# Will this change to a Trainium2 kernel pass its check?

The kernel runs 4 model parts in a row (aimv2, gmlpb, mamba370, rnnt) on the 8 cores of one Trainium2 chip. It is written with Tile and Bass and kept as a source tree under src/, which a build step joins into one file. The check builds it, runs it in the instruction-level simulator with the race detector on, and compares the outputs with a reference. The source before the change passes.

## The change

~~~diff
--- a/src/aimv2/attention.py
+++ b/src/aimv2/attention.py
@@ -95,6 +95,8 @@
         engines = ((nc.vector, k.dve), (nc.scalar, k.act))
         banks = k.bank[4:8]
         counts = [offset.product(k, i, bank) for i, bank in enumerate(banks)]
+        k.pe.hold(nc.sync, counts[3])
+        k.stream.issue("wzv")
         turned = [turn.copy(*at) for at in engines * 2]
         added = [offset.product_out(k, i, bank, counts[i], *engines[i % 2]) for i, bank in enumerate(banks)]
         for lane, c in turned[0:2]:
--- a/src/aimv2/dense.py
+++ b/src/aimv2/dense.py
@@ -13,8 +13,8 @@
     nc = k.nc
     with section(k, "aimv2_dense"):
         own, turn = Own(k), Turn(k)
+        k.stream.issue("wout0")
         rows = constants(k, k.io[0])
-        k.stream.issue("wout0")
         own.last_sums()
         own.sums(0)
         own.last_root()
@@ -51,7 +51,7 @@
         counts = [first_sums(k, 0, bank, cols=cols, late=(gate_up.GROUPS[-1][0], ready[-1])) for bank, cols in pieces]
         sums = gate_up.later(k, 0, (k.bank[1], k.bank[2]))
         ready = dense_in.norm_in(k, [(lambda i=i, p=p: first_out(k, 0, *p, counts[i]), p[1]) for i, p in enumerate(pieces)], k.bank[4])
-        k.stream.issue("down11")
+        k.stream.issue("down10")
         nc.scalar.preload_act_table_set(GELU)
         left = gate_up.later_out(k, 0, (k.bank[1], k.bank[2]), sums)
         k.io[0].hold(nc.tensor, rows)
@@ -66,6 +66,8 @@
         banks = [k.bank[b] for b in (3, 6, 7)]
         k.act.hold(nc.tensor, done[0])
         counts = dense_in.first_half(k, banks)
+        k.pe.hold(nc.sync, counts[-1])
+        k.stream.issue("down11")
         k.act.hold(nc.tensor, done[2])
         turn.tiles(k.bank[0:2], 2)
         sums = gate_up.later(k, 1, (k.bank[2], k.bank[4]))
--- a/src/common/outputs.py
+++ b/src/common/outputs.py
@@ -27,7 +27,7 @@
         return gather(k, ("y1_all", 768, 512, _tokens(k["y1"], ABC)), ("y0_all", 768, 1024, _tokens(k["y0_0"], ABC)))
 def store_early(k, y1, y0):
     mark = k.nc.dram_tensor("mark", [1, 16], BF16)
-    with k.tc.issue_after(k.nc.sync.dma_start(out=mark[:, :], in_=k["recv5_1"][0:1, 0, 0:16]).ins):
+    with k.tc.issue_after(k.nc.sync.dma_start(out=mark[:, :], in_=k["recvb_1"][0:1, 0, 0, 0:16]).ins):
         store(k, k.outs[1], y1[:])
         store(k, k.outs[0][0:768, :], y0[:])
 def late(k, after):
--- a/src/mamba370/own.py
+++ b/src/mamba370/own.py
@@ -18,29 +18,28 @@
     view, c = flip(k, bank, k["y1"][0:AB, :], AB, 4)
     k.pe.hold(k.nc.scalar, c)
     return k.act(k.nc.scalar.copy(k["y1T"][:], view))
-def gains(k, tiles, engine, lane):
-    k.stream.ready(engine, *sorted({f"mwo{t // 8}" for t in tiles}))
-    for t in tiles:
-        w, g = k[f"mwo{t // 8}"][:, t % 8], column(k, "mamba370_g_o", 16)[:, t:t + 1]
-        last = engine.activation(w, w, ACT.Copy, scale=g) if engine is k.nc.scalar else engine.tensor_scalar(w, w, g, None, ALU.mult)
-    return lane, lane(last)
-def squares(k):
-    nc, (m0, m1) = k.nc, (k[f"recv5_{f}"] for f in range(2))
-    first = k.act(nc.scalar.activation(k["sq"][:, 0], m0[:], ACT.Square))
-    return first, k.dve(nc.vector.tensor_tensor(k["sq"][:, 1], m1[:], m1[:], ALU.mult))
-def scale(k, squared, bank):
-    for f, lane in enumerate((k.act, k.dve)):
-        lane.hold(k.nc.tensor, squared[f])
+def gained(k):
+    nc, out = k.nc, []
+    for f in range(2):
+        m = k[f"recv5_{f}"]
+        c = k.dve(nc.vector.tensor_tensor(k["mg"][:, f], m[:], k["gfull"][:, f], ALU.mult))
+        out.append((c, k.act(nc.scalar.activation(k["sq"][:, f], m[:], ACT.Square))))
+    return out
+def scale(k, ready, bank):
+    for f in range(2):
+        k.act.hold(k.nc.tensor, ready[f][1])
         for c in range(CORES):
             last = mm(k, bank[:, 0:AB], k["ones"][:], k["sq"][:, f, c, :], f == c == 0, f == 1 and c == CORES - 1)
     return rstd(k, k["mrs"][:], bank[:, 0:AB], [(k.pe, k.pe(last))], 1 / INNER)
-def w_out(k, bank):
+def w_out(k, ready, bank):
     out = _tiles(bank)
+    k.stream.ready(k.nc.tensor, "mwo0", "mwo1")
     for f in range(2):
+        k.dve.hold(k.nc.tensor, ready[f][0])
         for c in range(CORES):
             for t in range(4):
                 tile = 2 * c + f
-                last = mm(k, out[:, t], k[f"mwo{tile // 8}"][:, tile % 8, 128 * t:128 * t + 128], k[f"recv5_{f}"][:, c, :], f == c == t == 0, f == 1 and c == 7)
+                last = mm(k, out[:, t], k[f"mwo{tile // 8}"][:, tile % 8, 128 * t:128 * t + 128], k["mg"][:, f, c, :], f == c == t == 0, f == 1 and c == 7)
         if f:
             k.pe(last)
         yield
--- a/src/mamba370/partial.py
+++ b/src/mamba370/partial.py
@@ -1,15 +1,19 @@
 from src.common.dims import ALU
 from src.common.vectors import column
-BANKS = ((3, "F0"), (6, "X3"), (4, "F1"), (1, "Uz1"))
+BANKS = ((3, "F0"), (0, "behind"), (2, "Uz0"), (7, "vd"))
 class Partial:
     def __init__(self, k, s):
         self.k, self.s = k, s
     def gain(self):
-        k, nc = self.k, self.k.nc
-        k.stream.ready(nc.vector, "mwos")
+        k, g = self.k, self.k.nc.gpsimd
+        self.s.need(g, "dt")
         for f in range(2):
-            last = nc.vector.tensor_scalar(k["mwos"][:, f], k["mwos"][:, f], column(k, "own_g_o", 2)[:, f:f + 1], None, ALU.mult)
-        self.s.mark("wo", k.dve, last)
+            cols = column(k, "mamba370_g_o", 16).rearrange("p (c f) -> p f c", f=2)[:, f]
+            g.tensor_copy(k["gfull"][:, f], cols.unsqueeze(2).to_broadcast([128, 8, 64]))
+        k.stream.ready(g, "mwos")
+        for f in range(2):
+            last = g.tensor_scalar(k["mwos"][:, f], k["mwos"][:, f], column(k, "own_g_o", 2)[:, f:f + 1], None, ALU.mult)
+        self.s.mark("wo", k.pool, last)
     def product(self, t):
         k, s, nc = self.k, self.s, self.k.nc
         number, reader = BANKS[t]
--- a/src/mamba370/plan.py
+++ b/src/mamba370/plan.py
@@ -40,6 +40,8 @@
     "sendb_1": (W + 2048, [128, CORES, 2, AB], BF16),
     "recvb_0": (RECV, [128, CORES, 2, AB], BF16),
     "recvb_1": (RECV + 2048, [128, CORES, 2, AB], BF16),
+    "gfull": (W + 20480, [128, 2, CORES, AB], BF16),
+    "mg": (W + 24576, [128, 2, CORES, AB], BF16),
     "sq": (W + 26624, [128, 2, CORES, AB], BF16),
     "y2": (W + 22528, [AB, DIM], BF16),
     "y1T": (W + 19712, [128, 4, AB], BF16),
--- a/src/mamba370/sequence.py
+++ b/src/mamba370/sequence.py
@@ -1,7 +1,6 @@
 from src.common.lanes import Steps
-from src.common.pe import warm
 from src.common.section import behind, finished, section
-from src.mamba370 import link, own, steps
+from src.mamba370 import link, steps
 from src.mamba370.mix import Mix
 from src.mamba370.partial import Partial
 from src.mamba370.project import Project, in_order
@@ -19,6 +18,7 @@
         rows = biases(k, k.io[0])
         p.dense("3", bank[1])
         steps.sizes(k, s, bank[7])
+        part.gain()
         p.evac("3", *dve)
         p.dense("2", bank[2])
         steps.logs(k, s, bank[7])
@@ -86,14 +86,12 @@
         mix.join(3)
         mix.product(3)
         mix.finish(1)
-        part.gain()
-        gained = [own.gains(k, tiles, *engine) for tiles, engine in ((range(0, 5), dve), (range(10, 14), act))]
         for t in range(4):
             part.product(t)
             part.out(t, *(act if t % 2 else dve))
-        gained += [own.gains(k, tiles, *engine) for tiles, engine in ((range(5, 10), dve), (range(14, 16), act))]
-        for h in range(2):
-            finished(k, f"mwo{h}", *gained)
+        for b, name in ((1, "Uz1"), (4, "F1"), (5, "X2"), (6, "X3")):
+            finished(k, f"bank{b}", s.at[name])
+        finished(k, ["dtap", "dskip"], s.at["K1"])
         finished(k, "pre", s.at["C0"])
         finished(k, "u", s.at["K1"])
         finished(k, [f"th{n}" for n in range(4)], s.at["Uz0"])
@@ -103,5 +101,4 @@
             finished(k, f"sendb_{f}", s.at[f"O{2 * f}"], s.at[f"O{2 * f + 1}"])
         k.stream.release("mwos", *s.at["Y3"])
         behind(k)
-        warm(k, k.bank[7], 1)
 
--- a/src/rnnt/last.py
+++ b/src/rnnt/last.py
@@ -14,10 +14,10 @@
         drive.biases(k, state)
         first_n = loop.early(k, state)
         padded = k.pool(nc.gpsimd.memset(k["trC"][:], 0.0))
-        squared = own.squares(k)
-        product = Feed(own.w_out(k, k.bank[2]))
+        gained = own.gained(k)
+        product = Feed(own.w_out(k, gained, k.bank[2]))
         product.take()
-        scale = own.scale(k, squared, k.bank[3])
+        scale = own.scale(k, gained, k.bank[3])
         product.drain()
         nc.scalar.preload_act_table_set(SIGMOID)
         ready = own.add(k, scale, k.bank[2], k.pe.n, "y2T0")
--- a/src/schedule.py
+++ b/src/schedule.py
@@ -11,7 +11,7 @@
 from src.rnnt.last import last
 from src.rnnt import loads as rnnt_loads
 LOADS = [*gmlpb_loads.POSITION, *aimv2_loads.FIRST, mamba_loads.W_IN[0], gmlpb_loads.W_OUT[0], *mamba_loads.W_IN[1:], *aimv2_loads.DOWN[0],
-         *gmlpb_loads.W_IN, *aimv2_loads.DOWN[1][:2], gmlpb_loads.W_OUT[1], aimv2_loads.DOWN[1][2], *mamba_loads.W_OUT, *rnnt_loads.GATES[2:],
+         *gmlpb_loads.W_IN, *aimv2_loads.DOWN[1][:2], gmlpb_loads.W_OUT[1], aimv2_loads.DOWN[1][2], mamba_loads.W_OUT[2], *mamba_loads.W_OUT[:2], *rnnt_loads.GATES[2:],
          *rnnt_loads.GATES[:2], *rnnt_loads.DENSE]
 SLOT = [*range(14), 1,
         0, 14, 2, 3,
@@ -19,7 +19,7 @@
         7, 0, 2,
         8, 9,
         10, 11,
-        13, 12, 0,
+        0, 13, 12,
         2, 7, 1, 14,
         10, 3, 4, 8, 0]
 def run(k):
~~~

## Review

The diff moves part.gain() early in src/mamba370/sequence.py, drops gains and warm, and adds finished calls. What does the unchanged sequence do in lines 1-80, and which banks and marks exist there?

~~~text
$ cat -n src/mamba370/sequence.py | sed -n '1,80p'
1	from src.common.lanes import Steps
2	from src.common.pe import warm
3	from src.common.section import behind, finished, section
4	from src.mamba370 import link, own, steps
5	from src.mamba370.mix import Mix
6	from src.mamba370.partial import Partial
7	from src.mamba370.project import Project, in_order
8	from src.rnnt.loads import biases
9	EXP = "exp_and_others"
10	def sequence(k):
11	    nc, bank = k.nc, k.bank
12	    act, dve = (nc.scalar, k.act), (nc.vector, k.dve)
13	    with section(k, "mamba_sequence"):
14	        s = Steps(k)
15	        p, mix, part = Project(k, s), Mix(k, s, bank[5:7]), Partial(k, s)
16	        in_order(k, s)
17	        s.need(nc.sync, "in4")
18	        k.stream.issue("rin1")
19	        rows = biases(k, k.io[0])
20	        p.dense("3", bank[1])
21	        steps.sizes(k, s, bank[7])
22	        p.evac("3", *dve)
23	        p.dense("2", bank[2])
24	        steps.logs(k, s, bank[7])
25	        nc.scalar.preload_act_table_set(EXP)
26	        p.dense("0", bank[0])
27	        p.evac("2", *dve)
28	        steps.softplus(k, s)
29	        steps.run(k, s, bank[7])
30	        p.dense("1", bank[1], "E3")
31	        p.evac("0", *act)
32	        steps.parts(k, s, bank[7])
33	        steps.rows(k, s, bank[7])
34	        p.evac("1", *act)
35	        p.conv("2", bank[3])
36	        steps.rows_out(k, s, bank[7])
37	        p.conv("3", bank[4])
38	        p.tanh("2")
39	        mix.spread(0)
40	        p.silu("2")
41	        mix.spread(1)
42	        p.tanh("3")
43	        mix.cut(0)
44	        p.conv("1", bank[3], "U2")
45	        p.silu("3")
46	        mix.near(0)
47	        mix.cut(1)
48	        p.conv("0", bank[4], "U3")
49	        p.tanh("1")
50	        mix.near(1)
51	        link.links(k, s, [bank[2], bank[0], bank[7]])
52	        p.silu("1")
53	        p.tanh("0")
54	        p.dense("z1", bank[1], "E1")
55	        link.diagonal(k, s)
56	        mix.far(0)
57	        p.silu("0")
58	        link.behind(k, s)
59	        mix.acc = bank[3:5]
60	        mix.spread(2)
61	        mix.skip(0, "U1")
62	        link.turn_values(k, s, bank[7], "behind")
63	        mix.far(1)
64	        mix.cut(2)
65	        mix.join(0)
66	        mix.spread(3)
67	        mix.skip(1, "U0")
68	        p.dense("z0", bank[2], "behind")
69	        k.stream.release("wf", k.pe, k.pe.n)
70	        p.tanh("z1")
71	        link.values(k, s, bank[7])
72	        mix.near(2)
73	        mix.product(0)
74	        mix.cut(3)
75	        mix.join(1)
76	        mix.far(2)
77	        mix.product(1)
78	        p.silu("z1")
79	        p.tanh("z0")
80	        mix.near(3)
~~~

Lines 1-80 show the body up to mix.near(3) but not the finished calls at the end. bank[7], bank[0] and bank[2] are used in the middle. What do lines 80 to 108 mark finished, for which banks and tensors?

~~~text
$ cat -n src/mamba370/sequence.py | sed -n '80,108p'
80	        mix.near(3)
81	        mix.join(2)
82	        mix.far(3)
83	        mix.product(2)
84	        p.silu("z0")
85	        mix.finish(0)
86	        mix.join(3)
87	        mix.product(3)
88	        mix.finish(1)
89	        part.gain()
90	        gained = [own.gains(k, tiles, *engine) for tiles, engine in ((range(0, 5), dve), (range(10, 14), act))]
91	        for t in range(4):
92	            part.product(t)
93	            part.out(t, *(act if t % 2 else dve))
94	        gained += [own.gains(k, tiles, *engine) for tiles, engine in ((range(5, 10), dve), (range(14, 16), act))]
95	        for h in range(2):
96	            finished(k, f"mwo{h}", *gained)
97	        finished(k, "pre", s.at["C0"])
98	        finished(k, "u", s.at["K1"])
99	        finished(k, [f"th{n}" for n in range(4)], s.at["Uz0"])
100	        finished(k, "bmd", (k.io[0], rows))
101	        for f in range(2):
102	            finished(k, f"send5_{f}", s.at[f"F{f}"])
103	            finished(k, f"sendb_{f}", s.at[f"O{2 * f}"], s.at[f"O{2 * f + 1}"])
104	        k.stream.release("mwos", *s.at["Y3"])
105	        behind(k)
106	        warm(k, k.bank[7], 1)
~~~

The diff changes BANKS and gain in src/mamba370/partial.py. How does product use the bank number and the named reader, what does out write, and is the gain waited for on the tensor engine?

~~~text
$ cat -n src/mamba370/partial.py | sed -n '1,45p'
1	from src.common.dims import ALU
2	from src.common.vectors import column
3	BANKS = ((3, "F0"), (6, "X3"), (4, "F1"), (1, "Uz1"))
4	class Partial:
5	    def __init__(self, k, s):
6	        self.k, self.s = k, s
7	    def gain(self):
8	        k, nc = self.k, self.k.nc
9	        k.stream.ready(nc.vector, "mwos")
10	        for f in range(2):
11	            last = nc.vector.tensor_scalar(k["mwos"][:, f], k["mwos"][:, f], column(k, "own_g_o", 2)[:, f:f + 1], None, ALU.mult)
12	        self.s.mark("wo", k.dve, last)
13	    def product(self, t):
14	        k, s, nc = self.k, self.s, self.k.nc
15	        number, reader = BANKS[t]
16	        s.need(nc.tensor, "wo", reader)
17	        for f in range(2):
18	            s.need(nc.tensor, f"F{f}")
19	            last = nc.tensor.matmul(k.bank[number][:], k["mwos"][:, f, 128 * t:128 * t + 128], k[f"send5_{f}"][:].rearrange("p c l -> p (c l)"), start=f == 0, stop=f == 1)
20	        s.mark(f"Y{t}", k.pe, last)
21	    def out(self, t, engine, lane):
22	        k, s = self.k, self.s
23	        s.need(engine, f"Y{t}")
24	        copy = engine.copy if engine is k.nc.scalar else engine.tensor_copy
25	        s.mark(f"O{t}", lane, copy(k[f"sendb_{t // 2}"][:, :, t % 2, :], k.bank[BANKS[t][0]][:].rearrange("p (c l) -> p c l", c=8)))
~~~

The lines show finished for pre, u, th, bmd, send5 and sendb, the final warm on bank[7], and product waiting for wo, its reader and F0 and F1. Which lines of src define warm, finished, behind and the stream's ready, issue and release, and where is warm used?

~~~text
$ grep -rnE 'warm\(|def (finished|behind|section|issue|ready|release|need|mark|hold|at|prepare)\b|BANKS|behind"|"vd"|"Uz0"|"dtap|"dskip|"gfull"|"mg"|"pre"|"y2"|"sq"|"mwo|"recv5_|mwo\{|recv5_\{' src
src/aimv2/down.py:34:def release(k, *pieces):
src/aimv2/dense.py:36:        def behind(g):
src/aimv2/attention.py:47:        warm(k, k.bank[7], 8)
src/aimv2/attention.py:105:        warm(k, k.bank[3], 7)
src/schedule.py:38:    exchange.send(k, *[(k[f"recv5_{f}"][:], k[f"send5_{f}"][:], "R p S l -> S p R l") for f in range(2)])
src/schedule.py:39:    arrived = k.nc.gpsimd.tensor_copy(k["ghalf"][0:1, 1:2], k["recv5_1"][0:1, 0, 0:1])
src/common/section.py:3:def section(k, name):
src/common/section.py:18:def finished(k, names, *at):
src/common/section.py:25:def behind(k):
src/common/outputs.py:30:    with k.tc.issue_after(k.nc.sync.dma_start(out=mark[:, :], in_=k["recv5_1"][0:1, 0, 0:16]).ins):
src/common/outputs.py:35:        y2, rest, y3 = gather(k, ("y2_all", 512, 1024, _tokens(k["y2"], AB)), ("y0_rest", 512, 1024, _last(k["y0_1"])), ("y3_all", 480, 512, _halves(k["y3"])))
src/common/stream.py:25:    def issue(self, upto):
src/common/stream.py:34:    def ready(self, engine, *names):
src/common/stream.py:38:    def release(self, name, lane, count, last=True):
src/common/lanes.py:12:    def hold(self, engine, count=None):
src/common/lanes.py:33:    def need(self, engine, *names):
src/common/lanes.py:37:    def mark(self, name, lane, inst):
src/common/pe.py:37:def warm(k, bank, n, columns=512):
src/gmlpb/dense_out.py:49:        last = warm(k, k.bank[4], 1, 64)
src/gmlpb/dense_out.py:50:        k.pool(nc.gpsimd.memset(k["pre"][:, :, 0:4], 0.0))
src/mamba370/mix.py:30:        s.need(k.nc.vector, f"X{h}", "diagonal", "behind", *([f"R{h - 2}"] if h > 1 else []))
src/mamba370/mix.py:35:        s.mark(f"K{f}", k.pe, k.nc.tensor.matmul(self.acc[f][:], k["dskip"][:, f, :], k["u"][:, f, :], start=True, stop=False, skip_group_check=True))
src/mamba370/mix.py:39:        s.need(nc.tensor, f"J{h}", "vd")
src/mamba370/mix.py:41:            last = nc.tensor.matmul(out[:, 128 * a:128 * a + 128], k["vd"][:, a, h, :], k[f"lt{i}"][:, 128 * a:128 * a + 128], start=False, stop=a == 3, skip_group_check=True)
src/mamba370/mix.py:44:                last = nc.tensor.matmul(out[:, 128 * a + 128:512], k["vd"][:, a, h, :], k[f"lt{i}"][:, BLOCKS + lo:BLOCKS + lo + cols], start=False, stop=False, skip_group_check=True)
src/mamba370/link.py:15:def behind(k, s):
src/mamba370/link.py:21:    s.mark("behind", k.act, last)
src/mamba370/link.py:33:    s.mark("vd", k.dve, nc.vector.tensor_tensor(k["vd"][:].rearrange("p r h e -> p (r h) e"), bank[:].bitcast(BF16).rearrange("p (g e) -> p g e", e=64), dt, ALU.mult))
src/mamba370/partial.py:3:BANKS = ((3, "F0"), (6, "X3"), (4, "F1"), (1, "Uz1"))
src/mamba370/partial.py:9:        k.stream.ready(nc.vector, "mwos")
src/mamba370/partial.py:11:            last = nc.vector.tensor_scalar(k["mwos"][:, f], k["mwos"][:, f], column(k, "own_g_o", 2)[:, f:f + 1], None, ALU.mult)
src/mamba370/partial.py:15:        number, reader = BANKS[t]
src/mamba370/partial.py:19:            last = nc.tensor.matmul(k.bank[number][:], k["mwos"][:, f, 128 * t:128 * t + 128], k[f"send5_{f}"][:].rearrange("p c l -> p (c l)"), start=f == 0, stop=f == 1)
src/mamba370/partial.py:25:        s.mark(f"O{t}", lane, copy(k[f"sendb_{t // 2}"][:, :, t % 2, :], k.bank[BANKS[t][0]][:].rearrange("p (c l) -> p c l", c=8)))
src/mamba370/project.py:29:        for out, src in zip(time(k["pre"][:, int(f), 4:516]), cores(self.bank[f][:])):
src/mamba370/project.py:36:            last = k.nc.tensor.matmul(bank[:], k["dtap"][:, 4 * n + j, :], k["pre"][:, n, 1 + j:513 + j], start=j == 0, stop=j == 3)
src/mamba370/sequence.py:62:        link.turn_values(k, s, bank[7], "behind")
src/mamba370/sequence.py:68:        p.dense("z0", bank[2], "behind")
src/mamba370/sequence.py:96:            finished(k, f"mwo{h}", *gained)
src/mamba370/sequence.py:97:        finished(k, "pre", s.at["C0"])
(67 lines in all)
~~~

The diff adds gfull at W + 20480 and mg at W + 24576 in src/mamba370/plan.py. Which other tensors of that plan lie on those bytes, and what sizes and bases do they have?

~~~text
$ cat -n src/mamba370/plan.py | sed -n '1,75p'
1	from src.common.arena import CONST, EXTRA, RECV
2	from src.common.arena import WORK as W
3	from src.common.dims import AB, BF16, CORES, F32
4	from src.mamba370.config import DIM, T
5	PLAN = {
6	    "dtap": (W + 41856, [128, 16, 128], BF16),
7	    "dskip": (W + 45952, [128, 2, 128], BF16),
8	    "hn": (W + 16896, [AB, 512], BF16),
9	    "mjunk": (W + 17920, [AB, 512], BF16),
10	    "send4": (W + 18944, [128, 4, AB], BF16),
11	    "mstats": (W + 64896, [128, 8], F32),
12	    "recv4": (RECV + 8704, [128, CORES, 4, AB], BF16),
13	    "mhT": (W + 20448, [128, 4, T], BF16),
14	    "pre": (W + 24544, [128, 4, 516], BF16),
15	    "u": (W + 28672, [128, 4, T], BF16),
16	    "zs": (W + 9728, [128, 2, T], BF16),
17	    **{n: (CONST + 2688 + 64 * i, [128, 4, 4], F32) for i, n in enumerate(("xb", "ab", "da", "runp"))},
18	    "parts": (CONST + 3744, [128, 4, 12], BF16),
19	    "runt": (CONST + 3840, [128, 4, 4], F32),
20	    "run3": (W + 47872, [12, T], BF16),
21	    "runc": (W + 51968, [128, 4, 4], F32),
22	    "dtc": (W + 52032, [128, 4, 4], F32),
23	    "vd": (W + 52096, [128, 4, 4, 64], BF16),
24	    "gt": (W + 54144, [128, 1280], BF16),
25	    "fd0": (W + 56704, [128, 1280], BF16),
26	    "fd1": (W + 16896, [128, 1280], BF16),
27	    "lt0": (W + 59264, [128, 1280], BF16),
28	    "lt1": (W + 61824, [128, 1280], BF16),
29	    "dg0": (W + 6144, [128, 4, 128], F32),
30	    "dg1": (W + 49920, [128, 4, 128], F32),
31	    "th0": (W, [128, T], BF16),
32	    "th1": (W + 1024, [128, T], BF16),
33	    "th2": (W + 2048, [128, T], BF16),
34	    "th3": (W + 3072, [128, T], BF16),
35	    "send5_0": (EXTRA + 6144, [128, CORES, AB], BF16),
36	    "send5_1": (EXTRA + 7168, [128, CORES, AB], BF16),
37	    "recv5_0": (RECV + 12800, [128, CORES, AB], BF16),
38	    "recv5_1": (RECV + 13824, [128, CORES, AB], BF16),
39	    "sendb_0": (W, [128, CORES, 2, AB], BF16),
40	    "sendb_1": (W + 2048, [128, CORES, 2, AB], BF16),
41	    "recvb_0": (RECV, [128, CORES, 2, AB], BF16),
42	    "recvb_1": (RECV + 2048, [128, CORES, 2, AB], BF16),
43	    "sq": (W + 26624, [128, 2, CORES, AB], BF16),
44	    "y2": (W + 22528, [AB, DIM], BF16),
45	    "y1T": (W + 19712, [128, 4, AB], BF16),
46	    "mrs": (W + 6144, [128, AB], F32),
47	    "mpart": (W + 6400, [128, 4, AB], F32),
48	    "y2T0": (W + 7424, [128, 4, AB], BF16),
49	    "y2T1": (W + 8192, [128, 4, AB], BF16),
50	}
~~~

The grep located warm in src/common/pe.py line 37 and the lanes and stream definitions; the plan places mhT at W + 20448, below gfull at W + 20480. Do the products in src/mamba370/project.py read mhT?

~~~text
$ cat -n src/mamba370/project.py | sed -n '1,60p'
1	from src.common.dims import A, AB, ACT, ALU, CORES, STEPS
2	from src.mamba370.config import VAL, Z
3	def cores(t):
4	    t = t.rearrange("p (c l) -> p c l", c=CORES)
5	    return t[:, :, 0:A].rearrange("p c (i j) -> p c i j", i=STEPS), t[:, :, A:AB]
6	def time(t):
7	    return t[:, 0:480].rearrange("p (i c j) -> p c i j", i=STEPS, c=CORES), t[:, 480:512].rearrange("p (c j) -> p c j", c=CORES)
8	def in_order(k, s):
9	    nc, recv, hT = k.nc, k["recv4"], k["mhT"]
10	    for t, (engine, lane) in enumerate(((nc.vector, k.dve), (nc.scalar, k.act), (nc.vector, k.dve), (nc.scalar, k.act))):
11	        copy = engine.copy if engine is nc.scalar else engine.tensor_copy
12	        s.mark(f"in{t}", lane, copy(hT[:, t, 0:480].rearrange("p (i c j) -> p i c j", i=STEPS, c=CORES), recv[:, :, t, 0:A].rearrange("p c (i j) -> p i c j", i=STEPS)))
13	    s.mark("in4", k.dve, nc.vector.tensor_copy(hT[:, :, 480:512].rearrange("p k (c j) -> p k c j", c=CORES), recv[:, :, :, A:AB].rearrange("p c k j -> p k c j")))
14	class Project:
15	    def __init__(self, k, s):
16	        self.k, self.s, self.bank, self.slot = k, s, {}, {}
17	    def dense(self, f, bank, *after):
18	        k, s = self.k, self.s
19	        lo = Z + 128 * int(f[1]) if f[0] == "z" else VAL + 128 * int(f)
20	        s.need(k.nc.tensor, *after)
21	        for kt in range(4):
22	            last = k.nc.tensor.matmul(bank[:].rearrange("p (c l) -> p c l", c=CORES), k["wf"][:, kt, lo:lo + 128], k["recv4"][:, :, kt, :], start=kt == 0, stop=kt == 3)
23	        self.bank[f] = bank
24	        s.mark("P" + f, k.pe, last)
25	    def evac(self, f, engine, lane):
26	        k, s = self.k, self.s
27	        s.need(engine, "P" + f)
28	        copy = engine.copy if engine is k.nc.scalar else engine.tensor_copy
29	        for out, src in zip(time(k["pre"][:, int(f), 4:516]), cores(self.bank[f][:])):
30	            last = copy(out, src)
31	        s.mark("E" + f, lane, last)
32	    def conv(self, f, bank, *after):
33	        k, s, n = self.k, self.s, int(f)
34	        s.need(k.nc.tensor, "E" + f, *after)
35	        for j in range(4):
36	            last = k.nc.tensor.matmul(bank[:], k["dtap"][:, 4 * n + j, :], k["pre"][:, n, 1 + j:513 + j], start=j == 0, stop=j == 3)
37	        self.bank[f] = bank
38	        s.mark("C" + f, k.pe, last)
39	    def tanh(self, f):
40	        k, s, used = self.k, self.s, list(self.slot)
41	        n = self.slot[f] = len(used) % 4
42	        s.need(k.nc.scalar, ("P" if f[0] == "z" else "C") + f, *(["U" + used[-4]] if len(used) > 3 else []))
43	        s.mark("T" + f, k.act, k.nc.scalar.activation(k[f"th{n}"][:], self.bank[f][:], ACT.Tanh))
44	    def silu(self, f):
45	        k, s, n = self.k, self.s, self.slot[f]
46	        out = k["zs"][:, int(f[1]), :] if f[0] == "z" else k["u"][:, int(f), :]
47	        s.need(k.nc.vector, "T" + f)
48	        s.mark("U" + f, k.dve, k.nc.vector.scalar_tensor_tensor(out, k[f"th{n}"][:], 1.0, self.bank[f][:], ALU.add, ALU.mult))
~~~

The plan has to be turned into memory somewhere, and T decides the size of mhT. Which lines of src read or write mhT, define T, mark dt, or place a planned tensor?

~~~text
$ grep -rnE 'mhT|^T = |\bT, |T = |"dt"|"wf"|PLAN|def .*(arena|place|alloc)|io\[0\]|class .*Arena|tc\.(tile|alloc|free|release|sem)' src
src/main.py:2:from src.aimv2.plan import PLAN as AIMV2
src/main.py:3:from src.common.consts import PLAN as CONSTS
src/main.py:6:from src.common.vectors import PLAN as VECTORS
src/main.py:7:from src.gmlpb.plan import PLAN as GMLPB
src/main.py:8:from src.mamba370.plan import PLAN as MAMBA
src/main.py:9:from src.rnnt.plan import PLAN as RNNT
src/main.py:10:EIGHT = ("core_a", "core_b", "hbm")
src/aimv2/norm.py:5:ON_ACT = (5, 7, 9)
src/aimv2/config.py:2:T, DIM, SCALE = 1280, 1024, 0.088388348
src/aimv2/plan.py:1:from src.aimv2.config import DIM, T, TILES
src/aimv2/plan.py:5:XN, PT = 4, 8
src/aimv2/plan.py:6:PLAN = {
src/aimv2/dense.py:16:        rows = constants(k, k.io[0])
src/aimv2/dense.py:57:        k.io[0].hold(nc.tensor, rows)
src/aimv2/dense.py:58:        k.io[0].hold(nc.vector, rows)
src/aimv2/attention.py:15:FRONT = ("SQ0", "SQ1", "RT0", "SC0", "RT1", "T0", "SC1", "T1", "D0", "SQ2", "Wk", "D1", "RT2", "SC2", "k0a", "SQ3", "T2", "Wq", "RT3", "Ek0a",
src/aimv2/loads.py:10:FIRST = [(f"wo{j}", [128, 4, 1024], _cols("aimv2_w_o", 0, 1024, 512 * j, 512 * j + 512)) for j in range(2)]
src/aimv2/attend.py:66:    def place(self, b):
src/aimv2/gate_up.py:5:PART = [(8, 5), (13, 5), (18, 4)]
src/schedule.py:16:SLOT = [*range(14), 1,
src/common/section.py:8:    with k.tc.tile_critical(name=name, done=done):
src/common/kit.py:26:    def place(self, name, offset, shape, dtype=BF16):
src/common/arena.py:5:CONST = 0
src/common/arena.py:9:SLOT = 8 * KB
src/common/arena.py:12:class Arena:
src/common/arena.py:18:    def place(self, name, offset, shape, dtype=BF16):
src/common/lanes.py:3:        self.sem, self.n, self.seen = tc.alloc_semaphore(name), 0, {}
src/common/consts.py:3:PLAN = {
src/common/vectors.py:5:FIRST = {"gmlpb_g_a0": 0, "gmlpb_b_a0": 4, "mamba370_g_a": 8, "mamba370_g_o": 16, "taps": 32, "rnnt_g_m": 48, "rnnt_b_m": 52, "rnnt_b_mup": 56,
src/common/vectors.py:9:PLAN = {
src/gmlpb/config.py:1:T, DIM, HALF, OURS = 768, 512, 1536, 192
src/gmlpb/plan.py:4:from src.gmlpb.config import DIM, HALF, T, TILES
src/gmlpb/plan.py:6:PLAN = {
src/gmlpb/loads.py:25:W_OUT = [(f"wout{h}", [128, 6, DIM], _w_out(h)) for h in range(2)]
src/gmlpb/spatial.py:11:        recv, wposT = k["recv2"], k["wposT"]
src/mamba370/config.py:1:T, DIM, INNER, HEADS, HEAD = 512, 1024, 2048, 4, 64
src/mamba370/config.py:2:Z, VAL, DT = 0, 256, 768
src/mamba370/project.py:9:    nc, recv, hT = k.nc, k["recv4"], k["mhT"]
src/mamba370/project.py:22:            last = k.nc.tensor.matmul(bank[:].rearrange("p (c l) -> p c l", c=CORES), k["wf"][:, kt, lo:lo + 128], k["recv4"][:, :, kt, :], start=kt == 0, stop=kt == 3)
src/mamba370/sequence.py:19:        rows = biases(k, k.io[0])
(53 lines in all)
~~~

The dense products read recv4, not mhT, per lines 17-24 of src/mamba370/project.py. The last grep did not show the mark dt. How do section, finished and behind, located in src/common/section.py, order the memory and banks?

~~~text
$ cat -n src/common/section.py | sed -n '1,50p'
1	from contextlib import contextmanager
2	@contextmanager
3	def section(k, name):
4	    for lane in k.lanes:
5	        lane.restart()
6	    k.stream.restart()
7	    k.used, k.early, done = {}, {}, {}
8	    with k.tc.tile_critical(name=name, done=done):
9	        yield
10	        ends = [(lane, lane.n) for lane in k.lanes if lane.n and lane not in k.loose]
11	        for tensor_name, tensor in k.used.items():
12	            for lane, count in k.early.get(tensor_name, ends):
13	                done.setdefault((lane.sem, count), []).append(tensor[:])
14	        for lane in k.lanes:
15	            if lane.n:
16	                done.setdefault((lane.sem, lane.n), [])
17	    k.used = None
18	def finished(k, names, *at):
19	    last = {}
20	    for lane, count in at:
21	        last[lane] = max(count, last.get(lane, 0))
22	    at = tuple(last.items())
23	    for n in [names] if isinstance(names, str) else names:
24	        k.early[n] = at
25	def behind(k):
26	    t = k["scrap"]
27	    k.dve(k.nc.vector.memset(t[0:1, 0:1], 0.0))
28	    k.act(k.nc.scalar.copy(t[32:33, 0:1], k["eps"][32:33, :]))
29	    if k.pool.n:
30	        k.pool.hold(k.nc.gpsimd)
31	        k.pool(k.nc.gpsimd.memset(t[64:65, 0:1], 0.0))
~~~

The sequence calls steps.sizes and steps.logs around the new part.gain(), which needs dt on gpsimd. Where is dt marked, and is mhT read up to that mark?

~~~text
$ cat -n src/mamba370/steps.py | sed -n '1,75p'
1	from src.common.dims import ACT, ALU, BF16
2	from src.common.vectors import DT_BIAS
3	from src.mamba370.config import DT, T
4	def wide(t):
5	    return t.unsqueeze(1).to_broadcast([128, 4, 4])
6	def _total(bank):
7	    return bank[:, 16:32].rearrange("p (r h) -> p r h", r=4)
8	def sizes(k, s, bank):
9	    nc = k.nc
10	    s.need(nc.tensor, *[f"in{t}" for t in range(5)])
11	    for r in range(4):
12	        for kt in range(4):
13	            last = nc.tensor.matmul(bank[:, 4 * r:4 * r + 4], k["mhT"][:, kt, 128 * r:128 * r + 128], k["wf"][:, kt, DT:DT + 4], start=kt == 0, stop=kt == 3)
14	    s.mark("dt", k.pe, last)
15	def logs(k, s, bank):
16	    nc, act, xb, ab = k.nc, k.act, k["xb"], k["ab"]
17	    s.need(nc.vector, "dt")
18	    s.mark("xb", k.dve, nc.vector.tensor_tensor(xb[:], bank[:, 0:16].rearrange("p (r h) -> p r h", r=4), wide(k["spread"][:, DT_BIAS]), ALU.add))
19	    s.need(nc.scalar, "xb")
20	    for func, extra in ((ACT.Abs, {}), (ACT.Exp, {"scale": -1.0}), (ACT.Ln, {"bias": 1.0})):
21	        act.hold(nc.scalar)
22	        s.mark("ln", act, nc.scalar.activation(ab[:], (xb if func is ACT.Abs else ab)[:], func, **extra))
23	def softplus(k, s):
24	    nc, dve, dt = k.nc, k.dve, k["dtc"]
25	    s.need(nc.vector, "ln")
26	    s.mark("dtc", dve, nc.vector.scalar_tensor_tensor(dt[:], k["xb"][:], 0.0, k["ab"][:], ALU.max, ALU.add))
27	    s.need(nc.vector, "dtc")
28	    s.mark("da", dve, nc.vector.scalar_tensor_tensor(k["da"][:], dt[:], -1.0, wide(k["hf"][:]), ALU.mult, ALU.mult))
29	def run(k, s, bank):
30	    nc, da = k.nc, k["da"][:].rearrange("p r h -> p (r h)")
31	    s.need(nc.tensor, "da")
32	    nc.tensor.matmul(bank[:, 16:32], k["causalf"][:], da, start=True, stop=False, skip_group_check=True)
33	    for r in (3, 2, 1):
34	        last = nc.tensor.matmul(bank[:, 32 - 4 * r:32], k["onef"][:].to_broadcast([128, 128]), da[:, 0:4 * r], start=False, stop=r == 1, skip_group_check=True)
35	    s.mark("run", k.pe, last)
36	def parts(k, s, bank):
37	    nc, dve, out, left, runt = k.nc, k.dve, k["parts"], k["runp"], k["runt"]
38	    s.need(nc.vector, "run")
39	    dve(nc.vector.tensor_copy(out[:, :, 0:4], _total(bank)))
40	    dve(nc.vector.tensor_copy(runt[:], _total(bank)))
41	    s.mark("columns", dve, nc.vector.tensor_scalar(k["runc"][:], _total(bank), -1.0, None, ALU.mult))
42	    dve.hold(nc.vector)
43	    dve(nc.vector.tensor_tensor(left[:], runt[:], out[:, :, 0:4], ALU.subtract))
44	    dve.hold(nc.vector)
45	    dve(nc.vector.tensor_copy(out[:, :, 4:8], left[:]))
46	    dve.hold(nc.vector)
47	    s.mark("parts", dve, nc.vector.tensor_tensor(out[:, :, 8:12], left[:], out[:, :, 4:8], ALU.subtract))
48	def rows(k, s, bank):
49	    nc, ps = k.nc, bank[:].bitcast(BF16)[0:12, T:2 * T]
50	    s.need(nc.tensor, "parts")
51	    for r in range(4):
52	        last = nc.tensor.transpose(ps[:, 128 * r:128 * r + 128], k["parts"][:, r, :], k["ident"][:])
53	    s.mark("turned", k.pe, last)
54	def rows_out(k, s, bank):
55	    s.need(k.nc.vector, "turned")
56	    s.mark("rows", k.dve, k.nc.vector.tensor_copy(k["run3"][:], bank[:].bitcast(BF16)[0:12, T:2 * T]))
~~~

Line 14 of src/mamba370/steps.py marks dt after the mhT matmuls, so gfull waits for those; behind in section.py adds a gpsimd end when pool counts. Which marks in src/mamba370/link.py cover the last readers of banks 0 and 7, and what does behind mark?

~~~text
$ grep -rnE 's\.(need|mark)|bank|self\.acc|k\.pool|^def |    def ' src/mamba370/link.py
3:def links(k, s, banks):
5:    s.places = ((banks[0], 0), (banks[1], 0), (banks[2], 0), (banks[1], 384))
6:    s.need(nc.tensor, "U2", "U3")
7:    for a, (bank, at) in enumerate(s.places):
9:        s.mark(f"L{a}", k.pe, nc.tensor.matmul(bank[:, at:at + T - t0], k["u"][:, 2, t0:t0 + 128], k["u"][:, 3, t0:T], start=True, stop=True))
10:def diagonal(k, s):
11:    s.need(k.nc.vector, "L3")
12:    for a, (bank, at) in enumerate(s.places):
13:        last = k.nc.vector.tensor_tensor(k["gt"][:, 128 * a:128 * a + 128], bank[:, at:at + 128], k["causal"][:], ALU.mult)
14:    s.mark("diagonal", k.dve, last)
15:def behind(k, s):
16:    s.need(k.nc.scalar, "diagonal")
18:        bank, at = s.places[a]
20:        last = k.nc.scalar.copy(k["gt"][:, BLOCKS + lo:BLOCKS + lo + n], bank[:, at + 128:at + 128 + n])
21:    s.mark("behind", k.act, last)
22:def turn_values(k, s, bank, *after):
23:    nc, ps = k.nc, bank[:].bitcast(BF16)
24:    s.need(nc.tensor, "U0", "U1", *after)
28:    s.mark("V", k.pe, last)
29:def values(k, s, bank):
31:    s.need(nc.vector, "V", "dtc")
33:    s.mark("vd", k.dve, nc.vector.tensor_tensor(k["vd"][:].rearrange("p r h e -> p (r h) e"), bank[:].bitcast(BF16).rearrange("p (g e) -> p g e", e=64), dt, ALU.mult))
~~~

The lines of link.py show behind on act after diagonal as the end for bank 0, and vd on DVE reading the transposed values of turn_values; banks 5 and 6 were not shown. How does src/common/stream.py, behind the reordered LOADS and SLOT, wait for slot owners and count arrivals?

~~~text
$ cat -n src/common/stream.py | sed -n '1,60p'
1	from src.common.arena import RING, SLOT, SLOTS
2	from src.common.lanes import Lane
3	from src.common.section import finished
4	class Stream:
5	    def __init__(self, k, loads, slots):
6	        self.k, self.loads, self.next = k, loads, 0
7	        self.lane = [Lane(k.tc, f"slot{s}") for s in range(SLOTS + 1)]
8	        self.slot = {load[0]: s for load, s in zip(loads, slots, strict=True)}
9	        self.holder, self.freed = {}, set()
10	        self.credit, self.arrival = {}, {}
11	        k.lanes += self.lane
12	        k.loose |= set(self.lane)
13	    def restart(self):
14	        self.credit, self.arrival = {}, {}
15	    def take(self, engine):
16	        name, shape, _ = self.loads[self.next]
17	        s = self.slot[name]
18	        old = self.holder.get(s)
19	        assert old is None or old in self.freed, f"{name} would overwrite {old}, which is still in use"
20	        for lane, count in self.credit.pop(s, ()):
21	            lane.hold(engine, count)
22	        self.holder[s] = name
23	        self.next += 1
24	        return self.k.place(name, RING + SLOT * s, shape)
25	    def issue(self, upto):
26	        k = self.k
27	        while upto not in self.holder.values() or self.holder[self.slot[upto]] != upto:
28	            name, _, parts = self.loads[self.next]
29	            t, lane = self.take(k.nc.sync), self.lane[self.slot[name]]
30	            for where, src in parts(k):
31	                lane.dma(k.nc.sync.dma_start(out=t[where], in_=src))
32	            self.arrival[name] = lane.n
33	            finished(k, name, (lane, lane.n))
34	    def ready(self, engine, *names):
35	        for name in names:
36	            if name in self.arrival:
37	                self.lane[self.slot[name]].hold(engine, self.arrival[name])
38	    def release(self, name, lane, count, last=True):
39	        s = self.slot[name]
40	        arrived = [(self.lane[s], self.arrival[name])] if name in self.arrival else []
41	        finished(self.k, name, *arrived, (lane, count))
42	        if last:
43	            self.credit[s] = ((lane, count),)
44	            self.freed.add(name)
~~~

Lines 38-44 of stream.py show that release sets the credits, and line 19, in take, asserts that the old holder of a slot was freed. What is the schedule order of store_early against the recvb exchange, on which lanes are the X and F marks, and which places lie near W + 20480?

~~~text
$ grep -rnE 'store_early|exchange\.send|sequence\(k|[^a-z]last\(k|stream\.issue\(|s\.mark\(f"[XF]|\(W \+ (19[5-9]|20|21|22[0-4])[0-9]+,|recvb' src
src/aimv2/plan.py:8:    "wqkv": (W + 20480, [128, 3, 8, 128], BF16),
src/aimv2/dense.py:17:        k.stream.issue("wout0")
src/aimv2/dense.py:23:        k.stream.issue("wpg")
src/aimv2/dense.py:40:                k.stream.issue(ISSUE[g])
src/aimv2/dense.py:54:        k.stream.issue("down11")
src/aimv2/attention.py:43:        k.stream.issue("gate4")
src/aimv2/attend.py:34:        s.mark(f"X{b}_{g}", k.act, last)
src/schedule.py:28:    exchange.send(k, (k["recv1a"][:], k["send1a"][:], turn), (k["recv1b"][:], k["send1b"][:], turn))
src/schedule.py:30:    exchange.send(k, (k["recv2"][0:ABC], k["gvn"][:].rearrange("p (s f) -> p s f", s=8), "R t S f -> S t R f"))
src/schedule.py:32:    exchange.send(k, *[(k[f"recv3_{q}"][:], k[f"send3_{q}"][:], "R f S t -> S f R t") for q in range(2)])
src/schedule.py:34:    exchange.send(k, (k["recv4"][:], k["send4"][:], "R p q l -> S p R q l"))
src/schedule.py:37:    sequence(k)
src/schedule.py:38:    exchange.send(k, *[(k[f"recv5_{f}"][:], k[f"send5_{f}"][:], "R p S l -> S p R l") for f in range(2)])
src/schedule.py:41:        exchange.send(k, *[(k[f"recvb_{i}"][:], k[f"sendb_{i}"][:], "R p S q l -> S p R q l") for i in range(2)])
src/schedule.py:42:    outputs.store_early(k, *early)
src/schedule.py:43:    last(k)
src/common/outputs.py:28:def store_early(k, y1, y0):
src/common/outputs.py:35:        y2, rest, y3 = gather(k, ("y2_all", 512, 1024, _tokens(k["y2"], AB)), ("y0_rest", 512, 1024, _last(k["y0_1"])), ("y3_all", 480, 512, _halves(k["y3"])))
src/gmlpb/plan.py:9:    "wposT": (W + 20480, [128, CORES, T], BF16),
src/gmlpb/dense_out.py:25:                k.stream.issue("down12")
src/gmlpb/spatial.py:22:                        k.stream.issue("wout1")
src/mamba370/mix.py:27:        s.mark(f"X{h}", k.act, last)
src/mamba370/mix.py:52:        s.mark(f"F{f}", k.dve, last)
src/mamba370/sequence.py:10:def sequence(k):
src/mamba370/sequence.py:18:        k.stream.issue("rin1")
src/mamba370/plan.py:13:    "mhT": (W + 20448, [128, 4, T], BF16),
src/mamba370/plan.py:33:    "th2": (W + 2048, [128, T], BF16),
src/mamba370/plan.py:40:    "sendb_1": (W + 2048, [128, CORES, 2, AB], BF16),
src/mamba370/plan.py:41:    "recvb_0": (RECV, [128, CORES, 2, AB], BF16),
src/mamba370/plan.py:42:    "recvb_1": (RECV + 2048, [128, CORES, 2, AB], BF16),
src/mamba370/plan.py:45:    "y1T": (W + 19712, [128, 4, AB], BF16),
src/mamba370/own.py:52:        last = mm(k, out, k["ident"][:], k[f"recvb_{piece}"][:, c, :, :], piece == c == 0, c == CORES - 1)
src/rnnt/last.py:8:def last(k):
src/rnnt/last.py:30:                k.stream.issue(LOADS[i])
~~~

The last lines put store_early after the recvb exchange, X and F marks on act and DVE, and no rnnt plan entry starting within W + 19500 to 22499. They did not show the slots, which tensors enter banks 5 and 6, or where wzv was issued. Does the changed kernel pass?

## Verdict

1. gfull, at W + 20480, overlaps mhT, at W + 20448. steps.py:10-14 marks dt after its mhT matmuls, project.py:22 reads recv4, and the new gain needs dt on gpsimd. No other mhT reader was seen, so this overlap is likely harmless. 2. mwos is scaled on gpsimd after stream.ready; wo is marked on the pool lane and partial.py:16 waits for it before each product. 3. Bank 0: link.py:16-21 marks behind on act after diagonal. Bank 7: vd at link.py:31-33 reads the turned values. Bank 2: Uz0 follows tanh z0 at project.py:47. Product waits for each. The dropped warm on bank 7 (sequence.py:106) removes a writer. 4. Early ends: K1 follows the PE readers of dtap and dskip; Uz1 and F1 cover banks 1 and 4. Banks 5 and 6 rest on X2 and X3 on act (mix.py:27), whose other readers were not read; open, likely sound. 5. store_early reads recvb_1, and schedule.py:41-42 puts the exchange first. 6. stream.py:19-21 asserts a freed slot and holds on emitted credits. The reordered loads keep slots 0, 13 and 12 in the diff, while the moved wzv and down11 issues were not traced to their releases; open. 7. mg, W + 24576 to 26624, touches neither y2, ending at 24576, nor sq, starting at 26624. The gain now scales the values instead of the weights, which is the same product apart from rounding. The issue order weighs most and likely comes out clean.

Forecast: passes.

## The check

~~~text
tile_stack_aimv2_gmlpb_mamba370_rnnt.py: 52 modules, 2240 lines
Relative error of output 0 in the simulator: 3.589e-03
Relative error of output 1 in the simulator: 5.473e-03
Relative error of output 2 in the simulator: 7.301e-03
Relative error of output 3 in the simulator: 8.536e-03
1 passed
~~~

## What the pass rests on

The check passed with relative errors from 3.589e-03 to 8.536e-03, so no opened hazard fired. The bytes W + 20480 to 22528 of gfull lie inside mhT, and dt is the wait in gain that separates them. Does the kernel fail when that one wait is taken away?

In src/mamba370/partial.py the need for dt holds gpsimd until the matmuls of steps.sizes have read mhT. gfull starts at W + 20480 inside mhT, which starts at W + 20448 and takes 4 x 512 x 2 = 4096 bytes. Without the need, gain writes gfull with no order against the copies of in_order, which write mhT, and the tensor engine, which reads it. The following wait for mwos is for a load and does not order the gfull copies before it. A data race should result.

~~~diff
--- a/src/mamba370/partial.py
+++ b/src/mamba370/partial.py
@@ -6,7 +6,6 @@
         self.k, self.s = k, s
     def gain(self):
         k, g = self.k, self.k.nc.gpsimd
-        self.s.need(g, "dt")
         for f in range(2):
             cols = column(k, "mamba370_g_o", 16).rearrange("p (c f) -> p f c", f=2)[:, f]
             g.tensor_copy(k["gfull"][:, f], cols.unsqueeze(2).to_broadcast([128, 8, 64]))
~~~

The build should pass and the simulator should stop with a RaceCondition on the shared bytes of mhT and gfull, between gpsimd and the vector, scalar or tensor engine; otherwise the read check likely names mhT and gfull as conflicting.

~~~text
tile_stack_aimv2_gmlpb_mamba370_rnnt.py: 52 modules, 2239 lines
E   concourse.bass_interp.WorkerRaceCondition: Worker process crashed during simulation: 1 (exit code 1), 2 (exit code 1), 3 (exit code 1), 4 (exit code 1), 5 (exit code 1), 8 (exit code 1)
E   Worker 1 raised bass_rust.RaceCondition: Single-core race (core 0)
E   WRITE(timed_kernel/gfull_3625) without proper synchronization with prior op WRITE(timed_kernel/mhT_3569) which is DVE instruction #202, but this WRITE is only synchronized with DVE instructions through #201.
E   Prior Instruction I-3570 : DVE TensorCopy wait:S[DMAHOSTGEN1_88]>=48 out=[dt.bfloat16@timed_kernel/mhT_3569_set:[[2048, 128], [1, 480]]] in=[dt.bfloat16@timed_kernel/recv4_2756_set:[[2048, 128], [6, 10], [256, 8], [1, 6]]]  update:S[dve]++1 layer=timed_kernel
E   Current Instruction I-3626 :  PL TensorCopy wait:S[dve]>=140 out=[dt.bfloat16@timed_kernel/gfull_3625_set:[[1024, 128], [1, 512]]] in=[dt.float32@timed_kernel/cols_1256_set+16:[[98, 128], [2, 8], [0, 64]]]  layer=timed_kernel
E   Prior WRITE AP: PhysicalAccessPattern(ap=[[2048, 128], [1, 480]], offset=0, dtype=dt.bfloat16, dynamic_ap_info=None, memref='timed_kernel/mhT_3569', memsetref='timed_kernel/mhT_3569_set', shape_register=None, bass_ap=None)
E   Current WRITE AP: PhysicalAccessPattern(ap=[[1024, 128], [1, 512]], offset=0, dtype=dt.bfloat16, dynamic_ap_info=None, memref='timed_kernel/gfull_3625', memsetref='timed_kernel/gfull_3625_set', shape_register=None, bass_ap=None)
E   Shadow view of prior WRITE:1878
E   Shadow view of current WRITE:1892
E   Prior Instruction Traceback:
E     File "test_sim_stack_aimv2_gmlpb_mamba370_rnnt.py", line 1161, in test_tile_stack_aimv2_gmlpb_mamba370_rnnt
E       _rtest()
E     File "test_sim_stack_aimv2_gmlpb_mamba370_rnnt.py", line 867, in test_tile_stack_aimv2_gmlpb_mamba370_rnnt
E       _ret = tile_stack_aimv2_gmlpb_mamba370_rnnt_kernel(tc, ins, outs)
E     File "src/main.py:26, in tile_stack_aimv2_gmlpb_mamba370_rnnt_kernel
E       schedule__run(k)
E     File "src/schedule.py:37, in schedule__run
E       mamba370_sequence__sequence(k)
E     File "src/mamba370/sequence.py:15, in mamba370_sequence__sequence
E       mamba370_project__in_order(k, s)
E     File "src/mamba370/project.py:12, in mamba370_project__in_order
E       s.mark(f"in{t}", lane, copy(hT[:, t, 0:480].rearrange("p (i c j) -> p i c j", i=common_dims__STEPS, c=common_dims__CORES), recv[:, :, t, 0:common_dims__A].rearrange("p c (i j) -> p i c j", i=common_dims__STEPS)))
E   Current Instruction Traceback:
E     File "test_sim_stack_aimv2_gmlpb_mamba370_rnnt.py", line 1161, in test_tile_stack_aimv2_gmlpb_mamba370_rnnt
E       _rtest()
E     File "test_sim_stack_aimv2_gmlpb_mamba370_rnnt.py", line 867, in test_tile_stack_aimv2_gmlpb_mamba370_rnnt
E       _ret = tile_stack_aimv2_gmlpb_mamba370_rnnt_kernel(tc, ins, outs)
E     File "src/main.py:26, in tile_stack_aimv2_gmlpb_mamba370_rnnt_kernel
E       schedule__run(k)
E     File "src/schedule.py:37, in schedule__run
E       mamba370_sequence__sequence(k)
E     File "src/mamba370/sequence.py:21, in mamba370_sequence__sequence
E       part.gain()
E     File "src/mamba370/partial.py:11, in gain
E       g.tensor_copy(k["gfull"][:, f], cols.unsqueeze(2).to_broadcast([128, 8, 64]))
E   caused by RuntimeError: in instruction I-3626: OpDebugInfo(OpDebugInfoData { op_name: None, tensorizer_id: None, filename: Some("tile_stack_aimv2_gmlpb_mamba370_rnnt.py"), lineno: Some(1619), bass_funcname: Some("mamba370_partial__Partial.gain"), kernel_name: Some("test_tile_stack_aimv2_gmlpb_mamba370_rnnt:timed_kernel"), 
E   (The other workers' errors are in this exception's `raised`, and on stderr.)
1 failed
~~~

## Why

In src/mamba370/plan.py, gfull starts at W + 20480, inside mhT, which starts at W + 20448. In the changed Partial.gain, gpsimd first needs dt, which src/mamba370/steps.py marks on the last matmul of sizes; those matmuls read mhT and come after the five copies of in_order, for which sizes waits. The changed kernel passed. Without that need, the race detector raised RaceCondition: the gpsimd write of gfull was synchronized with DVE instructions through #201, while the mhT copy was #202. This isolates that wait only; the runs do not isolate the new banks, the added finished marks or the moved loads. In these runs of the changed kernel, gfull and mhT shared bytes: the kernel held with the write of gfull waiting for the last matmul of sizes on mhT, and raced without that wait.

Read before the verdict: src/mamba370/sequence.py:1-80, src/mamba370/sequence.py:80-108, src/mamba370/partial.py:1-45, src/mamba370/plan.py:1-75, src/mamba370/project.py:1-60, src/common/section.py:1-50, src/mamba370/steps.py:1-75, src/common/stream.py:1-60.
